# Will this change to a Trainium2 kernel pass its check?

The kernel runs 4 model parts in a row (lintf, samvit, mingru, tinystar) on the 8 cores of one Trainium2 chip. It is written with Tile and Bass and kept as a source tree under src/, which a build step joins into one file. The check builds it, runs it in the instruction-level simulator with the race detector on, and compares the outputs with a reference. The source before the change passes.

## The change

~~~diff
--- a/src/common/stream.py
+++ b/src/common/stream.py
@@ -1,6 +1,6 @@
 from dataclasses import dataclass
 from concourse import mybir
-RING = 3
+RING = 6
 MB = 1 << 20
 @dataclass
 class Piece:
--- a/src/schedule.py
+++ b/src/schedule.py
@@ -31,16 +31,12 @@
 }
 FEEDS = {
     "lintf.load": 2.4,
-    "lintf.scatter": 0.3,
-    "lintf.gather": 2.9,
-    "lintf.mlp2": 1.2,
-    "samvit.norm": 4.0,
-    "samvit.swap2": 2.0,
-    "samvit.swap3": 3.0,
-    "samvit.mlp2": 1.2,
-    "mingru.gather": 2.0,
-    "mingru.scatter": 1.0,
-    "mingru.swap": 1.0,
+    "lintf.scatter": 0.5,
+    "lintf.gather": 3.2,
+    "lintf.mlp2": 1.5,
+    "samvit.norm": 5.0,
+    "samvit.swap2": 2.4,
+    "samvit.swap3": 4.5,
 }
 JOBS = {
     "rest": lintf_stages.rest,
@@ -60,11 +56,11 @@
     "samvit.swap2": [("rest", 1), ("y0", 2)],
     "samvit.swap3": [("rest", 1)],
     "samvit.mlp0": [("rest", 1), ("mingru", 2)],
-    "mingru.gather": [("rest_mlp", 3)],
-    "mingru.scatter": [("rest_mlp", 1)],
+    "mingru.gather": [("rest_mlp", 3), ("keys", 1)],
+    "mingru.scatter": [("rest_mlp", 1), ("keys", 2)],
     "mingru.mlp0": [("rest_mlp", 1), ("keys", 1), ("tinystar", 2)],
-    "mingru.mlp2": [("keys", 1)],
-    "tinystar.route": [("keys", 4), ("y0", 2)],
+    "mingru.mlp2": [("keys", 2)],
+    "tinystar.route": [("y0", 2)],
     "tinystar.gather": [("y1", 2), ("y2", 2)],
 }
 ORDERED = {mybir.EngineType.PE, mybir.EngineType.Activation, mybir.EngineType.DVE, mybir.EngineType.Pool, mybir.EngineType.SP}
~~~

## Review

The change raises RING in src/common/stream.py from 3 to 6 and alters FEEDS and job placement in src/schedule.py. What do FEEDS, JOBS and the ORDERED set of src/schedule.py hold?

~~~text
$ cat -n src/schedule.py | sed -n '1,80p'
1	from concourse import mybir
2	from src.common import consts
3	from src.common.ordering import Beside
4	from src.lintf import config as lintf
5	from src.lintf import load as lintf_load
6	from src.lintf import plan as lintf_plan
7	from src.lintf import stages as lintf_stages
8	from src.mingru import config as mingru
9	from src.mingru import load as mingru_load
10	from src.mingru import plan as mingru_plan
11	from src.mingru import stages as mingru_stages
12	from src.samvit import config as samvit
13	from src.samvit import load as samvit_load
14	from src.samvit import plan as samvit_plan
15	from src.samvit import stages as samvit_stages
16	from src.tinystar import attend as tinystar_attend
17	from src.tinystar import cache as tinystar_cache
18	from src.tinystar import config as tinystar
19	from src.tinystar import load as tinystar_load
20	from src.tinystar import plan as tinystar_plan
21	from src.tinystar import stages as tinystar_stages
22	STEPS = lintf_stages.STEPS + samvit_stages.STEPS + mingru_stages.STEPS + tinystar_stages.STEPS
23	STAGES = [name for name, _ in STEPS]
24	AHEAD = {
25	    "lintf.load": [consts.build],
26	    "lintf.q": [samvit_load.load_small],
27	    "lintf.mlp": [samvit_load.load_bias],
28	    "samvit.norm": [samvit_load.load_output],
29	    "samvit.attend": [mingru_load.load_small, tinystar_load.load_small],
30	    "samvit.qkv": [tinystar_attend.clear],
31	}
32	FEEDS = {
33	    "lintf.load": 2.4,
34	    "lintf.scatter": 0.3,
35	    "lintf.gather": 2.9,
36	    "lintf.mlp2": 1.2,
37	    "samvit.norm": 4.0,
38	    "samvit.swap2": 2.0,
39	    "samvit.swap3": 3.0,
40	    "samvit.mlp2": 1.2,
41	    "mingru.gather": 2.0,
42	    "mingru.scatter": 1.0,
43	    "mingru.swap": 1.0,
44	}
45	JOBS = {
46	    "rest": lintf_stages.rest,
47	    "rest_mlp": lintf_stages.rest_mlp,
48	    "keys": tinystar_cache.turn_keys,
49	    "samvit": samvit_stages.vectors,
50	    "mingru": mingru_stages.vectors,
51	    "tinystar": tinystar_stages.vectors,
52	    "y0": lintf_stages.sends,
53	    "y1": samvit_stages.sends,
54	    "y2": mingru_stages.sends,
55	}
56	PLACES = {
57	    "lintf.mlp0": [("samvit", 2)],
58	    "samvit.swap1": [("rest", 2)],
59	    "samvit.softmax": [("rest", 1)],
60	    "samvit.swap2": [("rest", 1), ("y0", 2)],
61	    "samvit.swap3": [("rest", 1)],
62	    "samvit.mlp0": [("rest", 1), ("mingru", 2)],
63	    "mingru.gather": [("rest_mlp", 3)],
64	    "mingru.scatter": [("rest_mlp", 1)],
65	    "mingru.mlp0": [("rest_mlp", 1), ("keys", 1), ("tinystar", 2)],
66	    "mingru.mlp2": [("keys", 1)],
67	    "tinystar.route": [("keys", 4), ("y0", 2)],
68	    "tinystar.gather": [("y1", 2), ("y2", 2)],
69	}
70	ORDERED = {mybir.EngineType.PE, mybir.EngineType.Activation, mybir.EngineType.DVE, mybir.EngineType.Pool, mybir.EngineType.SP}
71	SHARDS = lintf.SHARDS | samvit.SHARDS | mingru.SHARDS | tinystar.SHARDS
72	LANDINGS = lintf_plan.LANDINGS + samvit_plan.LANDINGS + mingru_plan.LANDINGS + tinystar_plan.LANDINGS
73	OUTPUTS = lintf.OUT + [samvit.OUT, mingru.OUT, tinystar.OUT]
74	EXCHANGES = 24
75	def slots():
76	    layers = lintf_plan.slots() + samvit_plan.slots() + mingru_plan.slots() + tinystar_plan.slots()
77	    return consts.slots(STAGES[0], STAGES[-1]) + layers
78	def run(env):
79	    for weights in (lintf_load.weights, samvit_load.weights, mingru_load.weights, tinystar_load.weights):
80	        env.stream.add(weights(env))
~~~

Lines 32 to 69 show FEEDS as per-stage amounts and PLACES as job portions per stage; keys has 1+1+4 before and 1+2+1+2 after. The use of FEEDS and ORDERED lies past line 80. What does run do with FEEDS, PLACES and ORDERED?

~~~text
$ cat -n src/schedule.py | sed -n '78,150p'
78	def run(env):
79	    for weights in (lintf_load.weights, samvit_load.weights, mingru_load.weights, tinystar_load.weights):
80	        env.stream.add(weights(env))
81	    env.feeds = FEEDS
82	    env.beside = Beside({name: job(env) for name, job in JOBS.items()}, PLACES)
83	    with env.tc.manual_schedule(engines=ORDERED):
84	        for name, step in STEPS:
85	            for early in AHEAD.get(name, ()):
86	                early(env)
87	            step(env)
88	        env.beside.finish()
89	    assert not env.stream.queue
90	    lintf_stages.store(env)
91	    samvit_stages.store(env)
92	    mingru_stages.store(env)
93	    tinystar_stages.store(env)
~~~

src/schedule.py line 89 asserts an empty queue. Line 48 makes turn_keys of src/tinystar/cache.py the job whose places the change moves. What does each yielded step of it touch, on which engine?

~~~text
$ cat -n src/tinystar/cache.py | sed -n '1,60p'
1	from src.common.arena import BF16
2	from src.tinystar.config import BLOCKS, E, PAIRS, PAST, RUN
3	def turn_keys(env):
4	    nc, k, kT = env.nc, env["tinystar.k"], env["tinystar.kT"]
5	    nc.gpsimd.memset(env["tinystar.q"][:], 0.0)
6	    eye = env.consts["ident"][:RUN, :RUN]
7	    for i in range(PAIRS):
8	        ps = env.arena.bank([128, BLOCKS, RUN], BF16, "psK", "side")
9	        for j in range(BLOCKS):
10	            for odd in range(2):
11	                nc.tensor.transpose(ps[E * odd : E * odd + E, j, :], k[:, 2 * i + odd, j, :], eye)
12	        copy = nc.scalar.copy if i % 2 else nc.vector.tensor_copy
13	        copy(kT[:, i, 0:PAST].rearrange("p (j r) -> p j r", j=BLOCKS), ps[:])
14	        yield
~~~

src/schedule.py line 82 builds a Beside from src/common/ordering.py. How does it step jobs at places, and what does finish do with jobs that remain?

~~~text
$ cat -n src/common/ordering.py | sed -n '1,60p'
1	from src.common.arena import F32
2	class Beside:
3	    def __init__(self, jobs, places):
4	        self.jobs, self.places, self.seen = jobs, places, set()
5	    def at(self, place):
6	        self.seen.add(place)
7	        for job, steps in self.places.get(place, ()):
8	            for _ in range(steps):
9	                assert next(self.jobs[job], "end") != "end", f"{job} has no more steps at {place}"
10	    def finish(self):
11	        assert self.seen >= set(self.places), set(self.places) - self.seen
12	        for name, job in self.jobs.items():
13	            assert next(job, "end") == "end", f"{name} is not over"
14	def warm(env, n, lane="ring"):
15	    if lane != "ring":
16	        return
17	    ones = env.consts["ones"]
18	    ps = env.kept.get("warm")
19	    if ps is None:
20	        ps = env.kept["warm"] = env.arena.bank([128, 4, 128], F32, "warm", "warm")
21	    for _ in range(n):
22	        env.nc.tensor.matmul(ps[:], ones[:], ones[:].unsqueeze(1).to_broadcast([128, 4, 128]), start=True, stop=True)
~~~

Line 8 of src/tinystar/cache.py goes to the arena for psK. How does src/common/arena.py place slots and banks?

~~~text
$ cat -n src/common/arena.py | sed -n '1,80p'
1	from dataclasses import dataclass
2	from concourse import mybir
3	BF16 = mybir.dt.bfloat16
4	F32 = mybir.dt.float32
5	ALIGN = 32
6	SBUF_BYTES = 206 * 1024
7	BANK_BYTES = 2048
8	LANES = {"ring": (0, 5), "side": (5, 7), "warm": (7, 8)}
9	def size(shape, dtype):
10	    n = 4 if dtype == F32 else 2
11	    for d in shape[1:]:
12	        n *= d
13	    return n
14	@dataclass(frozen=True)
15	class Slot:
16	    name: str
17	    shape: tuple
18	    first: str
19	    last: str
20	    dtype: object = BF16
21	    @property
22	    def nbytes(self):
23	        return -(-size(self.shape, self.dtype) // ALIGN) * ALIGN
24	def place(slots, stages):
25	    at = {s: i for i, s in enumerate(stages)}
26	    done, offsets = [], {}
27	    for s in sorted(slots, key=lambda s: (-s.nbytes, at[s.first])):
28	        a, b = at[s.first], at[s.last]
29	        assert a <= b, s
30	        busy = sorted((o, o + t.nbytes) for t, o in done if not (at[t.last] < a or b < at[t.first]))
31	        off = 0
32	        for lo, hi in busy:
33	            if lo - off >= s.nbytes:
34	                break
35	            off = max(off, hi)
36	        assert off + s.nbytes <= SBUF_BYTES, f"no room for {s.name}: {off + s.nbytes}"
37	        done.append((s, off))
38	        offsets[s.name] = off
39	    return offsets
40	class Arena:
41	    def __init__(self, tc, stack, slots, stages):
42	        self.slots = {s.name: s for s in slots}
43	        assert len(self.slots) == len(slots), "two slots of one name"
44	        self.offsets = place(slots, stages)
45	        self.sbuf = stack.enter_context(tc.sbuf_pool(name="arena", bufs=1))
46	        self.psum = stack.enter_context(tc.psum_pool(name="banks", bufs=1))
47	        self.tiles, self.turn, self.count = {}, {lane: lo for lane, (lo, _) in LANES.items()}, 0
48	    def __getitem__(self, name):
49	        if name not in self.tiles:
50	            s = self.slots[name]
51	            self.tiles[name] = self.sbuf.tile(list(s.shape), s.dtype, name=name.replace(".", "_"), tag=name, offset=self.offsets[name])
52	        return self.tiles[name]
53	    def bank(self, shape, dtype=F32, name="ps", lane="ring"):
54	        lo, hi = LANES[lane]
55	        k = -(-size(shape, dtype) // BANK_BYTES)
56	        at = self.turn[lane]
57	        at = lo if at + k > hi else at
58	        assert at + k <= hi, (lane, shape)
59	        self.turn[lane] = at + k
60	        self.count += 1
61	        name = f"{name}_{self.count}"
62	        return self.psum.tile(list(shape), dtype, name=name, tag=name, offset=at * BANK_BYTES)
~~~

The hazards are that keys steps run between rest_mlp steps and may share lane side banks with them, and the queue length of the load. What does rest_mlp of src/lintf/stages.py run, and in which lane?

~~~text
$ cat -n src/lintf/stages.py | sed -n '1,70p'
1	from src.common.acts import switch
2	from src.common.ordering import warm
3	from src.lintf.config import FIRST_ROWS, MLP, N, OUT, VEC
4	from src.lintf.load import load
5	from src.lintf.mix import mix, query
6	from src.lintf.mlp import mlp
7	from src.lintf.norm import norm_columns, norm_rows
8	from src.lintf.state import parts, total
9	def prepare(env):
10	    load(env)
11	    env.at("lintf.load")
12	    env.nc.gpsimd.memset(env["lintf.v"][:], 1.0)
13	    env.nc.gpsimd.memset(env["lintf.sbd"][:], 0.0)
14	    env.nc.gpsimd.memset(env["lintf.kbd"][:], 0.0)
15	    warm(env, 14)
16	def first_norm(env):
17	    norm_rows(env, lambda: VEC.turn(env))
18	    VEC.widen(env, "lintf_g_m", "lintf_b_m")
19	def queries(env):
20	    query(env)
21	    warm(env, 8)
22	def attention(env):
23	    total(env)
24	    for _ in mix(env, 0, "ring"):
25	        warm(env, 2)
26	def second_part(env):
27	    ready = norm_columns(env, 0, "ring")
28	    MLP[0].swap(env)
29	    env.at("lintf.swap", ready)
30	    switch(env, "gelu")
31	    for i, ready in enumerate(mlp(env, 0, "ring")):
32	        env.at(f"lintf.mlp{i}", ready)
33	    switch(env, "exp")
34	def rest(env):
35	    for _ in mix(env, 1, "side"):
36	        yield
37	    yield
38	    norm_columns(env, 1, "side")
39	    yield
40	    MLP[1].swap(env)
41	    yield
42	def rest_mlp(env):
43	    yield from mlp(env, 1, "side")
44	    yield
45	def sends(env):
46	    for half, at in enumerate(FIRST_ROWS):
47	        yield from OUT[half].send(env, env[f"lintf.y{half}"])
48	def store(env):
49	    for half, at in enumerate(FIRST_ROWS):
50	        OUT[half].store(env, env.outs[0][at : at + 8 * N, :])
51	STEPS = [("lintf.load", prepare), ("lintf.norm", first_norm), ("lintf.kv", parts), ("lintf.q", queries), ("lintf.mix", attention), ("lintf.mlp", second_part)]
~~~

Keys takes PSUM from lane side, which is banks 5 and 6 by src/common/arena.py line 8. Which other lines of src/ take a bank, and in which lane?

~~~text
$ grep -rnE 'bank\(|"side"|lane=' src
src/tinystar/mlp.py:12:        ps = env.arena.bank([128, 3, SEQS], F32, "psO")
src/tinystar/mlp.py:19:    ps = env.arena.bank([128, KT, N], F32, "psO")
src/tinystar/cache.py:8:        ps = env.arena.bank([128, BLOCKS, RUN], BF16, "psK", "side")
src/tinystar/attend.py:10:    ps = env.arena.bank([GROUP * len(pairs), 1024], F32, "psA")
src/tinystar/attend.py:30:    banks = [env.arena.bank([RUN + 1, half, n], BF16, "psT") for _ in range(2)]
src/tinystar/attend.py:45:    ps = env.arena.bank([128, N, 2, HEADS], F32, "psM")
src/tinystar/qkv.py:14:    ps = env.arena.bank([E, 1, N], F32, "psK")
src/samvit/attend.py:9:    ps = env.arena.bank([WIN, MT, WIN], F32, "psA")
src/samvit/attend.py:28:        turned = env.arena.bank([WIN, MT, WIN], BF16, "psP")
src/samvit/attend.py:36:    ps = env.arena.bank([128, MT, WIN], F32, "psN")
src/samvit/qkv.py:9:        banks[name] = env.arena.bank([128, MT, WIN], F32, "psQ")
src/samvit/qkv.py:11:    banks["v"] = env.arena.bank([WIN, COLS], F32, "psV")
src/common/matmuls.py:16:    ps = env.arena.bank([rows, width], F32, name)
src/common/outputs.py:4:def to_columns(env, src, blocks, name="psT", lane="ring"):
src/common/outputs.py:6:    ps = env.arena.bank([128, blocks, rows], BF16, name, lane)
src/common/outputs.py:10:def to_rows(env, src, name="psR", lane="side"):
src/common/outputs.py:12:    ps = env.arena.bank([n, k, 128], BF16, name, lane)
src/common/arena.py:8:LANES = {"ring": (0, 5), "side": (5, 7), "warm": (7, 8)}
src/common/arena.py:53:    def bank(self, shape, dtype=F32, name="ps", lane="ring"):
src/common/banks.py:4:    def __init__(self, env, kt, n, lane="ring"):
src/common/banks.py:6:        self.parts = [(env.arena.bank([128, hi - lo, n], F32, "psO", lane), lo, hi) for lo, hi in ((0, cut), (cut, kt))]
src/common/mlp.py:7:    def __init__(self, env, hid, h, rhs, w, bias, lane="ring"):
src/common/mlp.py:12:        self.banks = [env.arena.bank([128, hi - lo, self.n], F32, "psU", lane) for lo, hi in self.cuts]
src/common/vectors.py:28:        ps = env.arena.bank([128, self.n], BF16, "psV", "side")
src/common/pair_mlp.py:17:    def run(self, env, first, down, x1, y, lane="ring", through=None):
src/common/norms.py:21:    ps = env.arena.bank([128, n], F32, "psS", lane)
src/common/norms.py:26:def layer_norm(env, x, xb, count, eps, tag, lane="ring", doubled=()):
src/common/norms.py:38:def rms_norm(env, out, x, gain, count, eps, tag, lane="ring"):
src/common/ordering.py:14:def warm(env, n, lane="ring"):
src/common/ordering.py:20:        ps = env.kept["warm"] = env.arena.bank([128, 4, 128], F32, "warm", "warm")
src/mingru/mlp.py:9:    ps = env.arena.bank([128, 2, HT, N], F32, "psU")
src/mingru/plan.py:9:    out += [Slot(f"mingru.{t}", (CH, TIME), scan, scan, F32) for t in ("gate", "keep", "drop", "feed", "trail", "side")]
src/mingru/scan.py:9:    ps = env.arena.bank([CH, TIME], F32, "psG")
src/mingru/scan.py:17:    gate, keep, drop, feed, trail, side = (env[f"mingru.{n}"] for n in ("gate", "keep", "drop", "feed", "trail", "side"))
src/lintf/stages.py:35:    for _ in mix(env, 1, "side"):
src/lintf/stages.py:38:    norm_columns(env, 1, "side")
src/lintf/stages.py:43:    yield from mlp(env, 1, "side")
src/lintf/mix.py:10:    ps = env.arena.bank([128, KT, ROWS], F32, "psQ")
src/lintf/mix.py:18:    both = env.arena.bank([128, 2, KT, N], F32, "psN", lane)
src/lintf/norm.py:11:    banks = [env.arena.bank([128, 2, ROWS], BF16, "psT") for _ in range(2)]
(42 lines in all)
~~~

rest_mlp delegates to mlp of lane side, and PairMlp.run is at line 17 of src/common/pair_mlp.py. Where does it yield, and which side banks live across those yields?

~~~text
$ cat -n src/common/pair_mlp.py | sed -n '1,60p'
1	from concourse import mybir
2	from src.common.arena import Slot
3	from src.common.banks import Banks
4	ADD = mybir.AluOpType.add
5	class PairMlp:
6	    def __init__(self, tag, kt, ht, n):
7	        self.tag, self.kt, self.ht, self.n = tag, kt, ht, n
8	        self.landings = [f"{tag}.h_other", f"{tag}.part_other"]
9	    def slots(self, start, first, last):
10	        wide, hid = (128, self.kt, self.n), (128, self.ht, self.n)
11	        out = [Slot(name, wide, start, last) for name in self.landings]
12	        out += [Slot(f"{self.tag}.{s}", wide, first, last) for s in ("h_own", "part")]
13	        return out + [Slot(f"{self.tag}.hid{s}", hid, first, last) for s in range(2)]
14	    def swap(self, env):
15	        own, other = env[f"{self.tag}.h_own"], env[f"{self.tag}.h_other"]
16	        env.exchange.route(other[:], lambda rank: [(rank ^ 1, other[:], own[:])])
17	    def run(self, env, first, down, x1, y, lane="ring", through=None):
18	        nc, tag = env.nc, self.tag
19	        hids, other = [env[f"{tag}.hid{s}"] for s in range(2)], env[f"{tag}.h_other"]
20	        first(env[f"{tag}.h_own"], hids[0])
21	        yield None
22	        if through:
23	            banks = Banks(env, self.kt, self.n, lane)
24	            through(other, hids[1], banks)
25	        else:
26	            first(other, hids[1])
27	            banks = Banks(env, self.kt, self.n, lane)
28	            down(hids[1], banks, False)
29	        yield None
30	        part, landed = env[f"{tag}.part"], env[f"{tag}.part_other"]
31	        ready = banks.copy(part)
32	        env.exchange.route(landed[:], lambda rank: [(rank ^ 1, landed[:], part[:])])
33	        banks = Banks(env, self.kt, self.n, lane)
34	        down(hids[0], banks, True)
35	        yield ready
36	        banks.add_to(x1, x1, ADD)
37	        yield None
38	        nc.vector.tensor_tensor(y, x1, landed[:], ADD)
~~~

src/common/banks.py line 6 allocates two psO banks in the same lane by its printed line. Which methods of that object read its banks, and on which engine?

~~~text
$ cat -n src/common/banks.py | sed -n '1,40p'
1	from src.common.arena import F32
2	from src.common.matmuls import chain, tile_bias
3	class Banks:
4	    def __init__(self, env, kt, n, lane="ring"):
5	        self.env, cut = env, kt // 2
6	        self.parts = [(env.arena.bank([128, hi - lo, n], F32, "psO", lane), lo, hi) for lo, hi in ((0, cut), (cut, kt))]
7	    def open(self, bias=None, residual=None):
8	        self.fresh = bias is None and residual is None
9	        for ps, lo, hi in self.parts:
10	            if bias is not None:
11	                tile_bias(self.env, ps[:], bias, (lo, hi))
12	            for m in range(lo, hi if residual is not None else lo):
13	                chain(self.env, ps[:, m - lo, :], [residual(m)], first=bias is None and m == lo, last=False)
14	        return self
15	    def add(self, w, rhs, ks, last=True):
16	        ks = list(ks)
17	        for ps, lo, hi in self.parts:
18	            for k in ks:
19	                for m in range(lo, hi):
20	                    opens, closes = self.fresh and k == ks[0] and m == lo, last and k == ks[-1] and m == hi - 1
21	                    inst = chain(self.env, ps[:, m - lo, :], [(w[:, k, m * 128 : (m + 1) * 128], rhs(k))], opens, closes)
22	        self.fresh = False
23	        return inst
24	    def copy(self, out):
25	        (a, lo, mid), (b, _, hi) = self.parts
26	        self.env.nc.scalar.copy(out[:, lo:mid, :], a[:])
27	        return self.env.nc.vector.tensor_copy(out[:, mid:hi, :], b[:])
28	    def settle(self, xb, x):
29	        for ps, lo, hi in self.parts:
30	            self.env.nc.scalar.copy(xb[:, lo:hi, :], ps[:])
31	        for ps, lo, hi in reversed(self.parts):
32	            self.env.nc.vector.tensor_copy(x[:, lo:hi, :], ps[:])
33	    def add_to(self, out, x, op):
34	        for ps, lo, hi in self.parts:
35	            self.env.nc.vector.tensor_tensor(out[:, lo:hi, :], ps[:], x[:, lo:hi, :], op)
~~~

PairMlp.run line 33 takes both side banks in its third step, and line 36 reads them only after its yield; the change sets a keys step between. What does Tile do when a tile with an explicit offset overlaps one read later?

~~~text
$ grep -rnE 'overlap|released before|use.after.release|stale tile|auto.?release|implicit.*release' docs
(library or docs, not printed)
~~~

The search pointed to docs/trainium-docs/programming-models/02-tile.md, line 48 for tiles placed by hand and line 93 for releases. What waits does a new overlapping tile get?

~~~text
$ cat -n docs/trainium-docs/programming-models/02-tile.md | sed -n '44,100p'
(library or docs, not printed)
~~~

Line 48 of that Tile page shows that the first write of a tile placed by offset waits for the last use of the tiles written earlier on the same bytes. Does mlp in src/lintf/mlp.py pass the yields of PairMlp.run through unchanged?

~~~text
$ cat -n src/lintf/mlp.py | sed -n '1,40p'
1	from src.common.mlp import UpGelu, up_gelu, up_gelu_down
2	from src.lintf.config import HT, MLP
3	def mlp(env, half, lane):
4	    w_down, bias = env["lintf.w_mdown"], env["lintf.b_mdown"]
5	    def up(h, hid):
6	        return UpGelu(env, hid, h, lambda k: h[:, k, :], env["lintf.w_mup"], env["lintf.b_mup"], lane)
7	    def down(hid, banks, own):
8	        banks.open(bias[:] if own else None).add(w_down, lambda k: hid[:, k, :], range(HT))
9	    through = (lambda h, hid, banks: up_gelu_down(env, up(h, hid), w_down, banks)) if half == 0 else None
10	    x1, y = env[f"lintf.x1_{half}"], env[f"lintf.y{half}"]
11	    yield from MLP[half].run(env, lambda h, hid: up_gelu(env, up(h, hid)), down, x1[:], y[:], lane, through)
~~~

src/lintf/mlp.py line 11 passes the four yields of PairMlp.run through. The cycle rests on DVE keeping program order inside the manual schedule of src/schedule.py line 83. The bank cycle therefore stands. The early loads' waits stay open. Does the check refuse the kernel for that cycle?

## Verdict

1. The change widens the load ring, feeds weights earlier, and moves keys steps to mingru.gather and mingru.scatter, between rest_mlp steps.
2. Before, the first keys step followed the fifth rest_mlp step at mingru.mlp0, after PairMlp.run had read its banks (src/common/pair_mlp.py line 36).
3. Now mingru.gather runs three rest_mlp steps, then keys. Step three allocates Banks (line 33), fills them and yields at line 35; add_to at line 36 comes at mingru.scatter. Banks takes two tiles, one bank each. Lane side has two banks, 5 and 6 (src/common/arena.py line 8), so both are live.
4. psK of src/tinystar/cache.py line 8 must take one of them. Tile makes its first write wait for the older tile's last use, which is add_to on DVE. The copy of psK for i = 0 is on DVE (line 12), stands before add_to, and waits for the PE transposes. DVE is in ORDERED, so it cannot issue add_to first: transposes wait for add_to, add_to for the copy, the copy for the transposes. This is a cycle, and weighs most.
5. The count of keys steps, under the asserts of src/common/ordering.py lines 9 and 13, is 1+1+4 before and 1+2+1+2 after.
6. Line 89 of src/schedule.py asserts an empty queue; feeds sum to 19.5 (2.4+0.5+3.2+1.5+5.0+2.4+4.5). The queue length, the load ring and early-load waits were not fully read and stay open, with less weight.

Forecast: deadlock.

## The check

~~~text
tile_stack_lintf_samvit_mingru_tinystar.py: 50 modules, 1573 lines
E   concourse.bass_interp.DeadlockException: Deadlock detected!
E   Tile psK_60_7666 (needed by I-7667, InstMatmult from src/tinystar/cache.py:11) is waiting for a slot of tag 'psK_60' (without tag= or offset=, a tile's tag is its name) of pool 'banks' (bufs=1); live tiles on the bytes of that tag's free slots: psO_58_7627.
E   If tiles on the same bytes must be live at the same time, give one of them other bytes, for example with offset= or a larger ring window.
Core 0 deadlocked waiting for tile slot psK_60_7666 (space=PSUM, bytes=262144, tag=Some("psK_60_banks_98")) in I-7667
(cores stuck: [0]; every core's waits and its program are in check.log)
1 failed
~~~

## Finding the cause

The answer is yes: the build stopped at a slot cycle, with psK_60 waiting on live psO_58 as derived. Which lines of check.log name the instructions that wait?

~~~text
$ grep -rnE 'psO_5[0-9]|psO_59|psK_60|waiting for|stuck|next' check.log
2:Core 0, ins I-7668, InstMatmult from src/tinystar/cache.py:11 deadlocked waiting for instruction I-7667, InstMatmult from src/tinystar/cache.py:11 to start in instruction I-7668
3:Core 0, ins I-7669, InstMatmult from src/tinystar/cache.py:11 deadlocked waiting for instruction I-7668, InstMatmult from src/tinystar/cache.py:11 to start in instruction I-7669
4:Core 0, ins I-7669, InstMatmult from src/tinystar/cache.py:11 deadlocked waiting for instruction I-7667, InstMatmult from src/tinystar/cache.py:11 to start in instruction I-7669
5:Core 0, ins I-7670, InstMatmult from src/tinystar/cache.py:11 deadlocked waiting for instruction I-7669, InstMatmult from src/tinystar/cache.py:11 to start in instruction I-7670
6:Core 0, ins I-7670, InstMatmult from src/tinystar/cache.py:11 deadlocked waiting for instruction I-7667, InstMatmult from src/tinystar/cache.py:11 to start in instruction I-7670
7:Core 0, ins I-7670, InstMatmult from src/tinystar/cache.py:11 deadlocked waiting for instruction I-7668, InstMatmult from src/tinystar/cache.py:11 to start in instruction I-7670
8:Core 0, ins I-7671, InstMatmult from src/tinystar/cache.py:11 deadlocked waiting for instruction I-7668, InstMatmult from src/tinystar/cache.py:11 to start in instruction I-7671
9:Core 0, ins I-7671, InstMatmult from src/tinystar/cache.py:11 deadlocked waiting for instruction I-7670, InstMatmult from src/tinystar/cache.py:11 to start in instruction I-7671
10:Core 0, ins I-7671, InstMatmult from src/tinystar/cache.py:11 deadlocked waiting for instruction I-7667, InstMatmult from src/tinystar/cache.py:11 to start in instruction I-7671
11:Core 0, ins I-7671, InstMatmult from src/tinystar/cache.py:11 deadlocked waiting for instruction I-7669, InstMatmult from src/tinystar/cache.py:11 to start in instruction I-7671
12:Core 0, ins I-7672, InstMatmult from src/tinystar/cache.py:11 deadlocked waiting for instruction I-7668, InstMatmult from src/tinystar/cache.py:11 to start in instruction I-7672
13:Core 0, ins I-7672, InstMatmult from src/tinystar/cache.py:11 deadlocked waiting for instruction I-7670, InstMatmult from src/tinystar/cache.py:11 to start in instruction I-7672
14:Core 0, ins I-7672, InstMatmult from src/tinystar/cache.py:11 deadlocked waiting for instruction I-7667, InstMatmult from src/tinystar/cache.py:11 to start in instruction I-7672
15:Core 0, ins I-7672, InstMatmult from src/tinystar/cache.py:11 deadlocked waiting for instruction I-7671, InstMatmult from src/tinystar/cache.py:11 to start in instruction I-7672
16:Core 0, ins I-7672, InstMatmult from src/tinystar/cache.py:11 deadlocked waiting for instruction I-7669, InstMatmult from src/tinystar/cache.py:11 to start in instruction I-7672
17:Core 0, ins I-7673, InstMatmult from src/tinystar/cache.py:11 deadlocked waiting for instruction I-7668, InstMatmult from src/tinystar/cache.py:11 to start in instruction I-7673
[cut]
~~~

A likely cure is to run keys ahead of rest_mlp at mingru.gather. This needs tinystar.k loaded and tinystar.kT and tinystar.q free by then. Where else in src/ are these tiles named?

~~~text
$ grep -rnE 'tinystar\.(k|kT|q|pT0|pT1|v)"' src
src/tinystar/plan.py:9:        Slot("tinystar.k", (RUN, N, BLOCKS, E), pre, "mingru.mlp"),
src/tinystar/plan.py:10:        Slot("tinystar.v", (RUN + 1, N, BLOCKS, E), pre, att),
src/tinystar/plan.py:11:        Slot("tinystar.kT", (128, PAIRS, KEYS + 7), "mingru.norm", att),
src/tinystar/plan.py:27:        Slot("tinystar.q", (128, PAIRS, GROUP), "mingru.norm", att),
src/tinystar/plan.py:32:        Slot("tinystar.pT0", (RUN + 1, BLOCKS, 128), pre, att),
src/tinystar/plan.py:33:        Slot("tinystar.pT1", (RUN + 1, BLOCKS, 2 * GROUP), pre, att),
src/tinystar/cache.py:4:    nc, k, kT = env.nc, env["tinystar.k"], env["tinystar.kT"]
src/tinystar/cache.py:5:    nc.gpsimd.memset(env["tinystar.q"][:], 0.0)
src/tinystar/attend.py:9:    q, kT = env["tinystar.q"], env["tinystar.kT"]
src/tinystar/attend.py:40:    env.nc.gpsimd.memset(env["tinystar.v"][row, :, BLOCKS - 2, :], 0.0)
src/tinystar/attend.py:44:    nc, v, mixT, other = env.nc, env["tinystar.v"], env["tinystar.mixT"], env["tinystar.mix_odd"]
src/tinystar/qkv.py:10:    nc, h, kT, vn = env.nc, env["tinystar.h"], env["tinystar.kT"], env["tinystar.v_new"]
src/tinystar/qkv.py:13:    nc.sync.dma_start(env["tinystar.v"][RUN : RUN + 1, :, BLOCKS - 1, :], vn[:])
src/tinystar/qkv.py:21:    nc, h, q = env.nc, env["tinystar.h"], env["tinystar.q"]
~~~

With keys first at mingru.gather, psK would share side banks with older tiles of rest, whose first steps come from mix. Where does mix in src/lintf/mix.py yield, and is a side bank read after its last yield?

~~~text
$ cat -n src/lintf/mix.py | sed -n '1,60p'
1	from concourse import mybir
2	from src.common import acts
3	from src.common.arena import F32
4	from src.common.banks import Banks
5	from src.common.matmuls import chain, columns_out
6	from src.lintf.config import KT, N, ROWS
7	ALU = mybir.AluOpType
8	def query(env):
9	    hT = env["lintf.hT"]
10	    ps = env.arena.bank([128, KT, ROWS], F32, "psQ")
11	    columns_out(env, ps[:], env["lintf.w_q"], lambda k: hT[:, k, :], KT, env["lintf.b_q"][:])
12	    tmp = env["lintf.tmp"][:].rearrange("p (a b) -> p a b", a=KT)
13	    acts.elu_plus_one(env, env["lintf.qT"][:], ps[:], tmp, 2)
14	def mix(env, half, lane):
15	    nc, x = env.nc, env["lintf.x"]
16	    qT, mixT, den = env["lintf.qT"], env[f"lintf.mixT{half}"], env[f"lintf.den{half}"]
17	    cols = slice(half * N, (half + 1) * N)
18	    both = env.arena.bank([128, 2, KT, N], F32, "psN", lane)
19	    for i, w in enumerate(("kbd", "sbd")):
20	        for m in range(KT):
21	            chain(env, both[:, i, m, :], [(env[f"lintf.{w}"][:, m, :], qT[:, m, cols])])
22	    yield
23	    acts.inverse(env, den[:], both[:, 0], env.consts["eps6"])
24	    nc.vector.tensor_tensor(mixT[:], both[:, 1], den[:], ALU.mult)
25	    yield
26	    eye = env.consts["ident"][cols, cols]
27	    banks = Banks(env, KT, N, lane).open(env["lintf.b_o"][:], lambda m: (x[cols, m * 128 : (m + 1) * 128], eye))
28	    banks.add(env["lintf.w_o"], lambda k: mixT[:, k, :], range(KT))
29	    yield
30	    banks.settle(env[f"lintf.xb{half}"], env[f"lintf.x1_{half}"])
~~~

Side banks are also taken in src/lintf/norm.py through norm_columns of rest. Which helper does it hand the lane to?

~~~text
$ cat -n src/lintf/norm.py | sed -n '1,50p'
1	from concourse import mybir
2	from src.common import norms
3	from src.common.arena import BF16
4	from src.lintf.config import D, EPS, KT, ROWS, VEC
5	ALU = mybir.AluOpType
6	def norm_rows(env, between):
7	    nc, xhat, hT = env.nc, env["lintf.xhat"], env["lintf.hT"]
8	    norms.rows(env, xhat[:], env["lintf.x"][:], EPS, "lintf.r")
9	    between()
10	    gain, bias = VEC(env, "lintf_g_a"), VEC(env, "lintf_b_a")
11	    banks = [env.arena.bank([128, 2, ROWS], BF16, "psT") for _ in range(2)]
12	    for k in range(KT):
13	        nc.tensor.transpose(banks[k % 2][:, k // 2, :], xhat[:, k * 128 : (k + 1) * 128], env.consts["ident"][:])
14	    for k in range(KT):
15	        g, b, ps = gain[:, k : k + 1], bias[:, k : k + 1], banks[k % 2][:, k // 2, :]
16	        if k % 2:
17	            nc.scalar.activation(hT[:, k, :], ps, mybir.ActivationFunctionType.Identity, bias=b, scale=g)
18	        else:
19	            nc.vector.tensor_scalar(hT[:, k, :], ps, g, b, ALU.mult, ALU.add)
20	def norm_columns(env, half, lane):
21	    t = norms.layer_norm(env, env[f"lintf.x1_{half}"][:], env[f"lintf.xb{half}"][:], D, EPS, f"lintf.n{half}", lane)
22	    return norms.gain_bias(env, env[f"lintf.m{half}.h_own"], t, env["lintf_g_m.wide"], env["lintf_b_m.wide"])
~~~

The output names psK_60 waiting on psO_58, and those lines of src/lintf/mix.py and norm.py show rest settles its own banks by samvit.swap2 and samvit.swap3. The norms helper was not opened. Does running keys ahead of rest_mlp at mingru.gather cure the build cycle?

The build names psK_60, needed by the transpose I-7667 of src/tinystar/cache.py line 11, waiting for bytes that live psO_58 holds. The changed "mingru.gather" line of PLACES runs three rest_mlp steps and then a keys step. The third rest_mlp step allocates Banks in lane side (src/common/pair_mlp.py line 33), fills both of its two banks and yields at line 35. Its reader, add_to on line 36, is written only at mingru.scatter. The keys step wants one of those banks first. The transposes therefore wait for add_to on DVE; DVE issues in written order, and the copy of psK for i = 0 on DVE (cache.py line 12) stands ahead of add_to and waits for the transposes. The new ("keys", 1) at mingru.gather, after rest_mlp, set it off.

~~~diff
--- a/src/schedule.py
+++ b/src/schedule.py
@@ -56,7 +56,7 @@
     "samvit.swap2": [("rest", 1), ("y0", 2)],
     "samvit.swap3": [("rest", 1)],
     "samvit.mlp0": [("rest", 1), ("mingru", 2)],
-    "mingru.gather": [("rest_mlp", 3), ("keys", 1)],
+    "mingru.gather": [("keys", 1), ("rest_mlp", 3)],
     "mingru.scatter": [("rest_mlp", 1), ("keys", 2)],
     "mingru.mlp0": [("rest_mlp", 1), ("keys", 1), ("tinystar", 2)],
     "mingru.mlp2": [("keys", 2)],
~~~

The kernel likely builds and passes: psK of the first keys step is copied out before rest_mlp takes side banks, and at mingru.scatter add_to precedes the two keys steps. Feeds of 19.5 likely empty the queue. The remaining risk is the wider ring and the earlier loads, whose waits were not read in full.

~~~text
tile_stack_lintf_samvit_mingru_tinystar.py: 50 modules, 1573 lines
Relative error of output 0 in the simulator: 3.032e-03
Relative error of output 1 in the simulator: 4.171e-03
Relative error of output 2 in the simulator: 5.275e-03
Relative error of output 3 in the simulator: 5.823e-03
1 passed
~~~

## Why

In src/common/pair_mlp.py the third rest_mlp step takes two psO tiles, one per bank of lane side, and yields; add_to reads them in the fourth step, at mingru.scatter. The changed mingru.gather entry of src/schedule.py put a keys step between the two. Its psK tile needs one of those banks, so its transposes wait for add_to on DVE; the psK copy (src/tinystar/cache.py line 12), written ahead of add_to on DVE, waits for the transposes. The build stopped with psK_60 waiting on live psO_58; the DVE half is taken from the code. Swapping the two entries at mingru.gather alone, with RING and FEEDS left as changed, passed. In these runs, a keys step between the third and fourth rest_mlp steps failed, while keys steps before the first or after the fourth held.

Read before the verdict: src/schedule.py:1-80, src/schedule.py:78-150, src/tinystar/cache.py:1-60, src/common/ordering.py:1-60, src/common/arena.py:1-80, src/lintf/stages.py:1-70, src/common/pair_mlp.py:1-60, src/common/banks.py:1-40, docs/trainium-docs/programming-models/02-tile.md:44-100, src/lintf/mlp.py:1-40.
